# Will this change to a Trainium2 kernel pass its check?

The kernel runs 3 model parts in a row (pe, gru, lumina) on the 8 cores of one Trainium2 chip. It is written with Tile and Bass and kept as a source tree under src/, which a build step joins into one file. The check builds it, runs it in the instruction-level simulator with the race detector on, and compares the outputs with a reference. The source before the change passes.

## The change

~~~diff
--- a/src/common/banks.py
+++ b/src/common/banks.py
@@ -39,6 +39,7 @@
     ("l_score", (0, 1, 2), "l_att", "l_att", ()),
     ("l_max", (3, 4, 6), "l_att", "l_att", ()),
     ("l_out", (3, 4, 5), "l_att", "l_att", ("l_max",)),
+    ("l_turn", (0, 1), "l_att", "l_att", ("l_score",)),
     ("l_row", (7, 2), "l_att", "l_att", ("l_score",)),
     ("warm_att", (7,), "l_att", "l_att", ("l_row",)),
     ("early", (7,), "l_att", "l_att", ("l_row", "warm_att")),
--- a/src/common/softmax.py
+++ b/src/common/softmax.py
@@ -42,18 +42,9 @@
     k.act.after(*probs_free)
     ring.read[u] = (k.act, k.act.mark(nc.scalar.activation(out=probs, in_=ps, func=ACT.Exp, scale=scale)))
     return ring.read[u][1]
-def value_unit(k, out, values, probs, probs_mark, first, last):
-    k.pe.after(k.act, probs_mark)
-    return k.pe.mark(k.nc.tensor.matmul(out, lhsT=values, rhs=probs, start=first, stop=last))
 def weigh_unit(k, out, values, probs, mark, first, last):
     k.pe.after(k.act, mark)
     for t in range(out.shape[1]):
         inst = k.nc.tensor.matmul(out[:, t], lhsT=probs[:, t * P : (t + 1) * P], rhs=values, start=first and t == 0, stop=last, skip_group_check=True)
     return inst
-def halves(odd):
-    return (slice(64, 128), slice(0, 64)) if odd else (slice(0, 64), slice(64, 128))
-def log(k, out, sums):
-    return k.nc.scalar.activation(out=out, in_=sums, func=ACT.Ln)
-def inverse(k, out, logs):
-    return k.nc.scalar.activation(out=out, in_=logs, func=ACT.Exp, scale=-1.0)
 
--- a/src/lumina/attention.py
+++ b/src/lumina/attention.py
@@ -1,10 +1,11 @@
 from src.common import banks, softmax
 from src.common.names import ACT, AXIS, P
 from src.lumina.config import HEADS, SCALE, TILES, TOKENS
-BANKS_MAX, BANKS_ROW, BANKS_SCORE, BANKS_OUT = (banks.of(n) for n in ("l_max", "l_row", "l_score", "l_out"))
-def run(k, turns, v, beside, idle, spare):
+BANKS_MAX, BANKS_ROW, BANKS_SCORE, BANKS_OUT, BANKS_TURN = (banks.of(n) for n in ("l_max", "l_row", "l_score", "l_out", "l_turn"))
+EACH = 65
+def run(k, turns, v, beside, spare):
     nc, sb = k.nc, k.sb
-    maxima, rows, probs, done = {}, {}, {}, {}
+    maxima, rows, probs, divided = {}, {}, {}, {}
     turns[2].hold(k.pe)
     for h in range(HEADS):
         ps = sb.bank(BANKS_MAX[h])
@@ -35,22 +36,22 @@
     for h in range(HEADS):
         k.pe.after(k.dve, spared if h == HEADS - 1 else maxima[h])
         beside(h)
+        out = sb.bank(BANKS_OUT[h])[:, 0 : TILES * EACH].rearrange("p (t e) -> p t e", e=EACH)
         for t in range(TILES):
-            done[h] = softmax.value_unit(k, sb.bank(BANKS_OUT[h])[:, 0:TOKENS], sb.l_va[:, t, h], sb.l_PT[:, h, t], probs[h], t == 0, t == TILES - 1)
-    idle()
+            inst = softmax.weigh_unit(k, out, sb.l_va[:, t, h, 0:EACH], sb.l_PT[:, h, t], probs[h], t == 0, t == TILES - 1)
+        k.dve.after(k.pe, k.pe.mark(inst))
+        rec = sb.l_rec[:, h]
+        k.dve.chain(nc.vector.reciprocal(rec, out[:, :, 64]))
+        divided[h] = k.dve.mark(nc.vector.tensor_mul(sb.l_mixt[:, :, 64 * h : 64 * h + 64], out[:, :, 0:64], rec.unsqueeze(2).broadcast_to([P, TILES, 64])))
     mixed = {}
-    for group in ((0, 1), (2,)):
-        slot = group[0] // 2
-        for h in group:
-            mine, sums = softmax.halves(h == 1)
-            k.act.after(k.pe, done[h])
-            inst = softmax.log(k, sb.l_lnr[mine, slot], sb.bank(BANKS_OUT[h])[sums, 0:TOKENS])
-        k.act.chain(inst)
-        rows = slice(0, 64 * len(group))
-        k.dve.after(k.act, k.act.mark(softmax.inverse(k, sb.l_rl[rows, slot], sb.l_lnr[rows, slot])))
-        for h in group:
-            mine = softmax.halves(h == 1)[0]
-            k.dve.after(k.pe, done[h])
-            mixed[h] = k.dve.mark(nc.vector.tensor_mul(sb.l_mix[mine, h // 2], sb.bank(BANKS_OUT[h])[mine, 0:TOKENS], sb.l_rl[mine, slot]))
+    for slot, (heads, line, copy) in enumerate((((0, 1), k.act, nc.scalar.copy), ((2,), k.dve, nc.vector.tensor_copy))):
+        rows, cols = slice(0, 64 * len(heads)), slice(64 * heads[0], 64 * heads[-1] + 64)
+        ps = sb.bank_bf(BANKS_TURN[slot])[rows, 0:TOKENS]
+        k.pe.after(k.dve, divided[heads[-1]])
+        for t in range(TILES):
+            inst = nc.tensor.transpose(ps[:, t * P : (t + 1) * P], sb.l_mixt[:, t, cols], sb.k_ident[:, :])
+        line.after(k.pe, k.pe.mark(inst))
+        mark = line.mark(copy(sb.l_mix[rows, slot], ps))
+        mixed |= {h: (line, mark) for h in heads}
     return mixed
 
--- a/src/lumina/enter.py
+++ b/src/lumina/enter.py
@@ -50,6 +50,6 @@
     k.pool.after(k.pool, k.pool.n)
     nc.gpsimd.memset(sb.l_qa[64:128, :, :], 0.0)
     k.pool.chain(nc.gpsimd.memset(sb.l_ka[64:128, :, :], 1.0))
-    k.pool.chain(nc.gpsimd.memset(sb.l_va[:, :, :, :], 1.0))
+    k.pool.chain(nc.gpsimd.memset(sb.l_va[:, :, :, 64:65], 1.0))
     return k.pool.mark(nc.gpsimd.memset(sb.l_w_o[64:128, 1], 0.0))
 
--- a/src/lumina/layer.py
+++ b/src/lumina/layer.py
@@ -20,8 +20,7 @@
     def make(self):
         self.mark = self.turn()
 def weigh_heads(k, turns, v, early, spare):
-    mixed = attention.run(k, turns, v, early.seed, early.make, spare)
-    early.keep()
+    mixed = attention.run(k, turns, v, early.seed, spare)
     output.partials(k, mixed)
     return mixed
 def middle(k, x, idle, fill):
--- a/src/lumina/output.py
+++ b/src/lumina/output.py
@@ -13,7 +13,7 @@
         if m >= 4 and chunk == 0:
             k.pe.after(*spreads[m - 4])
         for h in ((0, 1), (2,))[chunk]:
-            k.pe.after(k.dve, mixed[h])
+            k.pe.after(*mixed[h])
         w = sb.l_w_o[:, chunk, m * P : (m + 1) * P]
         return nc.tensor.matmul(banks_of(m), lhsT=w, rhs=sb.l_mix[:, chunk], start=chunk == 0, stop=chunk == 1)
     for m in range(4):
--- a/src/lumina/plan.py
+++ b/src/lumina/plan.py
@@ -45,10 +45,10 @@
     ("l_t2", V0 + 29184, (P, 3, 256), BF, "l_qkv", "l_qkv"),
     ("l_qa", W_DN + 19456, (P, 3, 256), BF, "gru", "l_att"),
     ("l_ka", W_DN + 20992, (P, 3, 256), BF, "gru", "l_att"),
-    ("l_va", W_DN + 22528, (P, 2, 3, 128), BF, "gru", "l_att"),
+    ("l_va", W_DN + 22528, (P, 2, 3, 66), BF, "gru", "l_att"),
     ("l_PT", V0 + 35328, (P, 3, 2, 256), BF, "l_att", "l_att"),
-    ("l_lnr", V0 + 38400, (P, 2, 256), F32, "l_att", "l_att"),
-    ("l_rl", V0 + 40448, (P, 2, 256), F32, "l_att", "l_att"),
+    ("l_mixt", V0 + 38400, (P, 2, 192), BF, "l_att", "l_att"),
+    ("l_rec", V0 + 40448, (P, 3, 2), F32, "l_att", "l_att"),
     ("l_m2", V0 + 42496, (P, 6), BF, "l_att", "l_att"),
     ("l_mix", V0 + 42528, (P, 2, 256), BF, "l_in", "l_wo"),
     ("l_send", V0 + 43552, (P, 8, 12, 32), BF, "l_wo", "l_down"),
--- a/src/lumina/project.py
+++ b/src/lumina/project.py
@@ -45,10 +45,7 @@
     nc, sb = k.nc, k.sb
     ps = sb.bank(BANKS_V[t])[:, 0:192]
     k.act.after(k.pe, mark)
-    for head in range(3):
-        at = 64 * (head % 2)
-        inst = nc.scalar.copy(sb.l_va[:, t, head, at : at + 64], ps[:, 64 * head : 64 * head + 64])
-    return k.act.mark(inst)
+    return k.act.mark(nc.scalar.copy(sb.l_va[:, t, :, 0:64], ps.rearrange("p (h f) -> p h f", f=64)))
 def turn(k, i, mark):
     return rope.add(k, mark, BANKS[i], TOKENS, k.sb.l_t1[:, i], k.sb.l_t2[:, i], packs(k)[i][1])
 def angled(k, i, normed):
--- a/src/schedule.py
+++ b/src/schedule.py
@@ -45,11 +45,13 @@
         early, shifted, early_rows = gru.Early(k, g), [], []
         k.pe.after(k.pool, blanked)
         mixed = lumina.weigh_heads(k, turns, v, early, lambda: mlp.output_chunk(k, y, 7, seventh.ps, seventh.mark))
-        sixth = mlp.LateChunk(k, 6, banks.of("down_late"), [(k.dve, mixed[2])])
+        sixth = mlp.LateChunk(k, 6, banks.of("down_late"), [mixed[2]])
         def send_early():
             free = (k.act, k.act.n), (k.dve, k.dve.n)
+            early.make()
+            early.keep()
+            sixth.some(8)
             mark = early.rows()
-            sixth.some(16)
             shifted.append(mlp_of_lumina.shift_columns(k, free))
             k.pe.after(*mark)
             early_rows.append(mark)
~~~

## Review

The diff moves the lumina attention output from a log-and-exp normalisation to a transposed one. What does src/lumina/attention.py look like before the change, and what orders its banks and tiles?

~~~text
$ cat -n src/lumina/attention.py | sed -n '1,60p'
1	from src.common import banks, softmax
2	from src.common.names import ACT, AXIS, P
3	from src.lumina.config import HEADS, SCALE, TILES, TOKENS
4	BANKS_MAX, BANKS_ROW, BANKS_SCORE, BANKS_OUT = (banks.of(n) for n in ("l_max", "l_row", "l_score", "l_out"))
5	def run(k, turns, v, beside, idle, spare):
6	    nc, sb = k.nc, k.sb
7	    maxima, rows, probs, done = {}, {}, {}, {}
8	    turns[2].hold(k.pe)
9	    for h in range(HEADS):
10	        ps = sb.bank(BANKS_MAX[h])
11	        for t in range(TILES):
12	            inst = nc.tensor.matmul(ps[:, t * TOKENS : (t + 1) * TOKENS], lhsT=sb.l_qa[:, h, t * P : (t + 1) * P], rhs=sb.l_ka[:, h], start=True, stop=True)
13	        k.dve.after(k.pe, k.pe.mark(inst))
14	        maxima[h] = k.dve.mark(nc.vector.reduce_max(out=sb.l_m2[:, 2 * h : 2 * h + 2], in_=ps.rearrange("p (t n) -> p t n", t=TILES), axis=AXIS.X))
15	    ring = softmax.Pass(BANKS_ROW)
16	    def row(h):
17	        copier = (k.act, k.act, k.dve)[h]
18	        rows[h] = copier, softmax.max_rows(k, sb.l_m2[:, 2 * h : 2 * h + 2], maxima[h], TILES, ring, sb.l_qa[64:65, h], copier)
19	    def score(h):
20	        ps = sb.bank(BANKS_SCORE[h])
21	        k.pe.after(*rows[h])
22	        for t in range(TILES):
23	            inst = nc.tensor.matmul(ps[:, t * TOKENS : (t + 1) * TOKENS], lhsT=sb.l_ka[:, h, t * P : (t + 1) * P], rhs=sb.l_qa[:, h], start=True, stop=True)
24	        k.act.after(k.pe, k.pe.mark(inst))
25	        probs[h] = k.act.mark(nc.scalar.activation(out=sb.l_PT[:, h].rearrange("p t n -> p (t n)"), in_=ps, func=ACT.Exp, scale=SCALE))
26	    k.pe.after(k.act, v)
27	    row(0)
28	    row(1)
29	    score(0)
30	    row(2)
31	    spare()
32	    spared = k.dve.n
33	    score(1)
34	    score(2)
35	    for h in range(HEADS):
36	        k.pe.after(k.dve, spared if h == HEADS - 1 else maxima[h])
37	        beside(h)
38	        for t in range(TILES):
39	            done[h] = softmax.value_unit(k, sb.bank(BANKS_OUT[h])[:, 0:TOKENS], sb.l_va[:, t, h], sb.l_PT[:, h, t], probs[h], t == 0, t == TILES - 1)
40	    idle()
41	    mixed = {}
42	    for group in ((0, 1), (2,)):
43	        slot = group[0] // 2
44	        for h in group:
45	            mine, sums = softmax.halves(h == 1)
46	            k.act.after(k.pe, done[h])
47	            inst = softmax.log(k, sb.l_lnr[mine, slot], sb.bank(BANKS_OUT[h])[sums, 0:TOKENS])
48	        k.act.chain(inst)
49	        rows = slice(0, 64 * len(group))
50	        k.dve.after(k.act, k.act.mark(softmax.inverse(k, sb.l_rl[rows, slot], sb.l_lnr[rows, slot])))
51	        for h in group:
52	            mine = softmax.halves(h == 1)[0]
53	            k.dve.after(k.pe, done[h])
54	            mixed[h] = k.dve.mark(nc.vector.tensor_mul(sb.l_mix[mine, h // 2], sb.bank(BANKS_OUT[h])[mine, 0:TOKENS], sb.l_rl[mine, slot]))
55	    return mixed
~~~

The diff adds the bank entry l_turn on banks 0 and 1 sharing with l_score. What do the entries of src/common/banks.py say, and how is sharing checked?

~~~text
$ cat -n src/common/banks.py | sed -n '1,80p'
1	from src.common.stages import STAGES
2	ROWS = (
3	    ("tile", (0, 1), "start", "qkv", ()),
4	    ("q", (2,), "start", "qkv", ()),
5	    ("k", (3,), "start", "qkv", ()),
6	    ("pair", (4, 5), "start", "qkv", ()),
7	    ("v", (6,), "start", "qkv", ()),
8	    ("spare", (7,), "start", "qkv", ()),
9	    ("max", (0, 1, 2), "att", "att", ()),
10	    ("max_first", (1, 2, 3, 4), "att", "att", ("max",)),
11	    ("score", (3, 4, 5), "att", "att", ("max_first",)),
12	    ("out", (6, 7), "att", "att", ()),
13	    ("own", (1, 2), "att", "att", ("max", "max_first")),
14	    ("wo0", (0,), "att", "att", ("max",)),
15	    ("norm0", (1, 2), "att", "att", ("max", "max_first", "own")),
16	    ("wo1", (0,), "wo", "wo", ()),
17	    ("norm1", (1, 2), "wo", "wo", ()),
18	    ("up0", (3, 4, 0, 1), "wo", "up", ("wo1", "norm1")),
19	    ("wo2", (5,), "wo", "wo", ()),
20	    ("norm2", (6, 7), "wo", "wo", ()),
21	    ("up", (2, 5, 6, 7), "up", "up", ()),
22	    ("down", (0, 1, 2, 3), "down", "down", ()),
23	    ("rows0", (4, 7), "gru_out", "gru_out", ()),
24	    ("gate_rx", (0, 1), "gru", "gru", ()),
25	    ("gate_z", (2, 3), "gru", "gru", ()),
26	    ("gate_h", (4,), "gru", "gru", ()),
27	    ("state", (5, 6), "down", "gru", ()),
28	    ("warm_gru", (7,), "gru", "gru", ()),
29	    ("shift", (7, 3), "gru", "gru", ("gate_z", "warm_gru")),
30	    ("angles", (1,), "gru", "gru", ("gate_rx",)),
31	    ("late", (1, 3), "gru", "gru_out", ("gate_rx", "gate_z", "shift", "angles")),
32	    ("norm_x", (0, 2), "gru_out", "l_in", ()),
33	    ("rows1_late", (5,), "gru_out", "l_in", ()),
34	    ("down_last", (5,), "l_in", "l_qkv", ("rows1_late",)),
35	    ("warm_in", (3,), "l_in", "l_in", ()),
36	    ("pack", (0, 1, 2), "l_qkv", "l_qkv", ()),
37	    ("mean", (3, 4), "l_qkv", "l_qkv", ()),
38	    ("l_v", (6, 7), "l_qkv", "l_qkv", ()),
39	    ("l_score", (0, 1, 2), "l_att", "l_att", ()),
40	    ("l_max", (3, 4, 6), "l_att", "l_att", ()),
41	    ("l_out", (3, 4, 5), "l_att", "l_att", ("l_max",)),
42	    ("l_row", (7, 2), "l_att", "l_att", ("l_score",)),
43	    ("warm_att", (7,), "l_att", "l_att", ("l_row",)),
44	    ("early", (7,), "l_att", "l_att", ("l_row", "warm_att")),
45	    ("part", (0, 1, 2, 6), "l_wo", "l_wo", ()),
46	    ("sum", (7, 0), "l_wo", "l_wo", ("part",)),
47	    ("rows1_early", (3,), "l_wo", "l_wo", ()),
48	    ("l_norm", (3, 4), "l_wo", "l_wo", ("rows1_early",)),
49	    ("down_late", (5,), "l_wo", "l_wo", ()),
50	    ("shift2", (6,), "l_wo", "l_wo", ("part",)),
51	    ("warm_wo2", (6,), "l_wo", "l_wo", ("part", "shift2")),
52	    ("rows0_late", (7,), "l_wo", "l_wo", ("sum",)),
53	    ("gate", (0, 2, 3, 5), "l_ff", "l_ff", ()),
54	    ("gated", (1, 6, 4, 7), "l_ff", "l_ff", ()),
55	    ("part2", (0, 1, 2, 6), "l_down", "l_down", ()),
56	    ("sum2", (3, 4, 2, 6), "l_down", "l_down", ("part2",)),
57	    ("rows2", (5, 7, 0, 1), "l_down", "l_down", ("part2",)),
58	)
59	def checked(rows):
60	    stage, table = STAGES.index, {}
61	    for i, (name, banks, first, last, _) in enumerate(rows):
62	        for other, others, a, b, _ in rows[:i]:
63	            meet = stage(first) <= stage(b) and stage(a) <= stage(last) and set(banks) & set(others)
64	            assert not meet or other in rows[i][4], (other, name)
65	        table[name] = banks
66	    return table
67	TABLE = checked(ROWS)
68	def of(name):
69	    banks = TABLE[name]
70	    return banks[0] if len(banks) == 1 else banks
~~~

The diff moves early.make and early.keep into send_early. What does src/schedule.py do around that point?

~~~text
$ cat -n src/schedule.py | sed -n '1,80p'
1	from concourse import mybir
2	from src.common import banks, tables
3	from src.common.results import Rows
4	from src.common.sections import passage
5	from src.common.warm import warm
6	from src.gru import layer as gru
7	from src.gru.output import rows as rows_of
8	from src.lumina import enter, fold, project
9	from src.lumina import layer as lumina
10	from src.lumina import mlp as mlp_of_lumina
11	from src.pe import layer as pe
12	from src.pe import mlp
13	def run(k):
14	    with k.tc.manual_schedule(engines={mybir.EngineType.SP}):
15	        stages(k)
16	def stages(k):
17	    sb = k.sb
18	    y0, y0_last, y1 = Rows(k, "y0", 10, 768), Rows(k, "y0_last", 10, 256), Rows(k, "y1", 6, 768)
19	    y2 = [Rows(k, "y2a", 2, 768), Rows(k, "y2b", 2, 768)]
20	    with passage(k, "all", [row[0] for row in sb.rows], (y0, y1), (y0_last, *y2)):
21	        y, entry, angles = pe.run(k)
22	        angles.spread(k)
23	        ones, folded, y0_rows = enter.blank(k), fold.Fold(k), mlp.RowsOf(k, y, banks.of("rows0"))
24	        weights = lumina.Late(k)
25	        g, late = gru.run(k, entry, weights.beside, folded, angles.make)
26	        x, free = enter.norm_and_send(k, g, late, lambda: y0_rows.turn(range(3)))
27	        weights.behind()
28	        folded.scale()
29	        folded.weights()
30	        last = rows_of(k, sb.l_xT[:, 0:6], (k.dve, x), banks.of("rows1_late"), sb.g_y1[:, 1], k.act)
31	        y0_rows.turn(range(3, 6))
32	        wide, narrow = y0_rows.copy(slice(0, 768))
33	        for line, mark in free:
34	            k.pe.after(line, mark)
35	        project.seed(k, folded, (0,))
36	        seventh = mlp.LateChunk(k, 7, banks.of("down_last"), [(k.act, last)])
37	        seventh.some(20)
38	        k.pe.after(k.act, narrow)
39	        project.seed(k, folded, (1,))
40	        blanked = enter.blank_rows(k)
41	        k.x.arrived(k.pool, "nall")
42	        wide_rows, narrow_rows = (0, sb.pe_y0n[:, 0, 0:768], (k.act, wide)), (8, sb.pe_y0n[0:32, 1, 0:768], (k.act, narrow))
43	        k.x.to_first([y0.pieces(k, wide_rows, narrow_rows), y1.pieces(k, (4, sb.g_y1[0:32, 1], (k.act, last)))])
44	        turns, v = project.run(k, folded, angles.mark, ones, seventh.some)
45	        early, shifted, early_rows = gru.Early(k, g), [], []
46	        k.pe.after(k.pool, blanked)
47	        mixed = lumina.weigh_heads(k, turns, v, early, lambda: mlp.output_chunk(k, y, 7, seventh.ps, seventh.mark))
48	        sixth = mlp.LateChunk(k, 6, banks.of("down_late"), [(k.dve, mixed[2])])
49	        def send_early():
50	            free = (k.act, k.act.n), (k.dve, k.dve.n)
51	            mark = early.rows()
52	            sixth.some(16)
53	            shifted.append(mlp_of_lumina.shift_columns(k, free))
54	            k.pe.after(*mark)
55	            early_rows.append(mark)
56	        def send_rows(part, rows, *ready):
57	            k.x.to_first([y2[part].pieces(k, (0, rows, *ready))])
58	            y2[part].sent(k)
59	        x2 = lumina.middle(k, x, send_early, sixth.some)
60	        mlp.output_chunk(k, y, 6, sixth.ps, sixth.mark)
61	        wide, narrow = mlp.late_rows(k, y, banks.of("rows0_late"))
62	        last_rows = (0, sb.pe_y0n[:, 0, 768:1024], (k.act, wide)), (8, sb.pe_y0n[0:32, 1, 768:1024], (k.act, narrow))
63	        k.x.to_first([y0_last.pieces(k, *last_rows), y1.pieces(k, (0, sb.g_y1[0:64, 0], *early_rows))])
64	        y0_last.sent(k)
65	        warm(k, banks.of("warm_wo2"), 10)
66	        tables.use(k, tables.SILU)
67	        for out in (y0, y1):
68	            out.arrived(k, k.sp)
69	        k.x.arrived(k.sp, "h2b")
70	        mlp_of_lumina.run(k, x2, shifted[0], (k.act, narrow), send_rows)
71	        k.x.departed(k.pool, k.x.so_far())
72	    y0.store(k, k.outs[0], slice(0, 768), (k.nc.sync,) * 2)
73	    y1.store(k, k.outs[1])
74	    with passage(k, "wide", (), (y0_last,)):
75	        y0_last.arrived(k, k.sp)
76	    y0_last.store(k, k.outs[0], slice(768, 1024))
77	    with passage(k, "first", (), y2[:1]):
78	        y2[0].arrived(k, k.sp)
79	    y2[0].store(k, k.outs[2], slice(0, 768))
80	    with passage(k, "last", (), y2[1:]):
~~~

src/schedule.py builds gru.Early from src/gru/layer.py, and bank 7 is listed for early, l_row, warm_att, sum and rows0_late. What do seed, make, keep and rows of Early write, and in which bank?

~~~text
$ cat -n src/gru/layer.py | sed -n '1,80p'
1	from src.common import banks, tables
2	from src.common.lines import Batch
3	from src.common.warm import warm
4	from src.gru import load, output, state, steps
5	def prefetch(k, between):
6	    up, first = k.up_done, load.input_weights(k)
7	    between = [(key, [(out, in_)]) for key, out, in_ in between]
8	    for items, mark in ((first[:3], k.wo_done), (first[3:], up[0]), (load.recurrent_weights(k), up[3]), (between, up[7]), (load.output_weights(k), up[7])):
9	        for key, parts in items:
10	            k.stream.pieces(key, parts, [(k.pe, mark), (k.pool, k.x2_moved), (k.dve, k.x2_read)])
11	def small_loads(k, free):
12	    batch = Batch(k.tc, "gru_small")
13	    for line, mark in free:
14	        k.pool.after(line, mark)
15	    load.small(k, batch)
16	    return batch
17	class Entry:
18	    def __init__(self, k, small):
19	        self.k, self.g, self.small, self.blank = k, steps.Steps(), small, state.blank(k)
20	    def chunk(self, c, mark):
21	        if c == 0:
22	            state.first(self.k, self.g, self.small, self.blank)
23	        self.last = mark
24	def run(k, entry, start, fold, angles):
25	    g, late = entry.g, output.Output(k, 2, 1, banks.of("late"))
26	    def seed():
27	        k.pe.after(k.act, fold.rows)
28	        warm(k, banks.of("warm_gru"), 2)
29	        late.seed()
30	    def beside(parts):
31	        return lambda: [part() for part in parts]
32	    fills = {3: (fold.scale, fold.scale), 4: (fold.scale, fold.scale), 5: (fold.scale, fold.keep_shift)}
33	    steps.run(k, g, entry.last, {0: start, 4: beside((angles, fold.shift)), 5: seed}, fills)
34	    tables.use(k, tables.ATTENTION)
35	    return g, late
36	class Early:
37	    def __init__(self, k, g):
38	        self.k, self.g, self.part = k, g, output.Output(k, 0, 2, (banks.of("early"),))
39	    def seed(self, i):
40	        self.part.seed((i,))
41	    def make(self):
42	        self.made = self.part.add(self.g, 0)
43	    def keep(self):
44	        k = self.k
45	        k.act.after(k.pe, self.made)
46	        self.kept = k.act.mark(k.nc.scalar.copy(k.sb.g_yT[:, :, :], self.part.banks[0]))
47	    def rows(self):
48	        k = self.k
49	        return k.act, output.rows(k, k.sb.g_yT[:, :, :], (k.act, self.kept), banks.of("rows1_early"), k.sb.g_y1[:, 0], k.act)
~~~

weigh_heads calls output.partials. Where does src/lumina/output.py write bank 7 and bank 0, and where does the idle callback, send_early, fall?

~~~text
$ cat -n src/lumina/output.py | sed -n '1,75p'
1	from src.common import banks, consts, norm
2	from src.common.names import P
3	from src.common.warm import warm
4	from src.lumina import mod, reduce
5	from src.lumina.config import EPS, GATE_A, KC, OWN, PARTS, TOKENS, WIDTH
6	BANKS, BANKS_SUM, BANKS_NORM, BANK_SPARE = (banks.of(n) for n in ("part", "sum", "l_norm", "warm_wo2"))
7	def partials(k, mixed):
8	    nc, sb = k.nc, k.sb
9	    spreads, banks_of = [], lambda m: sb.bank(BANKS[m % 4])[:, 0:TOKENS]
10	    for i in range(2):
11	        k.stream.wait(k.pe, f"l_w_o{i}")
12	    def product(m, chunk):
13	        if m >= 4 and chunk == 0:
14	            k.pe.after(*spreads[m - 4])
15	        for h in ((0, 1), (2,))[chunk]:
16	            k.pe.after(k.dve, mixed[h])
17	        w = sb.l_w_o[:, chunk, m * P : (m + 1) * P]
18	        return nc.tensor.matmul(banks_of(m), lhsT=w, rhs=sb.l_mix[:, chunk], start=chunk == 0, stop=chunk == 1)
19	    for m in range(4):
20	        product(m, 0)
21	    for m in range(KC):
22	        if m >= 4:
23	            product(m, 0)
24	        mark = k.pe.mark(product(m, 1))
25	        spreads.append(reduce.spread(k, m, banks_of(m), mark))
26	        reduce.send(k, "att", spreads, "nall")
27	def finish(k, x_mark, idle, fill):
28	    nc, sb = k.nc, k.sb
29	    idle()
30	    parts = []
31	    k.dve.after(k.dve, x_mark)
32	    for part, chunks in enumerate(PARTS):
33	        x2 = sb.l_x2[:, chunks]
34	        reduce.gated(k, "att", part, BANKS_SUM[part], GATE_A, x2)
35	        rounded = k.dve.mark(nc.vector.tensor_add(sb.l_x2b[:, chunks], x2, sb.l_xT[:, chunks]))
36	        x2_mark = k.dve.mark(nc.vector.tensor_add(x2, x2, sb.l_xT[:, chunks]))
37	        parts += [(sb.l_x2b[:, m], k.dve, rounded) for m in range(chunks.start, chunks.stop)]
38	    total = norm.sums(k, parts, BANKS_NORM[0], OWN)
39	    def gather(part, mark):
40	        chunks = PARTS[part]
41	        k.pool.after(k.dve, mark)
42	        k.x.gather(f"h2{'ab'[part]}", sb.l_h2all[:, :, chunks].rearrange("p r c t -> p r (c t)"), sb.l_h2[:, chunks].rearrange("p c t -> p (c t)"), (k.pool, "att1"))
43	    steps = norm.split_norm(
44	        k, x2_mark, sb.l_x2[:, :, :], total, sb.l_c[:, :, :], sb.l_sq2[:, :, :], sb.l_rstd[:, 1], sb.l_rstd[:, 0], KC, OWN, WIDTH,
45	        consts.eps(k, EPS), BANKS_NORM, sb.l_h2[:, :, :], sb.l_g2[:, :], PARTS, gather,
46	    )
47	    next(steps)
48	    warm(k, BANK_SPARE, 3)
49	    k.pool.after(k.act, norm.finish(steps))
50	    k.x.gather("root", sb.l_rsall[:, :, :], sb.l_rstd[:, 0])
51	    fill()
52	    return x2_mark
~~~

The diff removes functions from src/common/softmax.py and reuses weigh_unit. What do max_rows, the class Pass and weigh_unit wait for?

~~~text
$ cat -n src/common/softmax.py | sed -n '1,60p'
1	from src.common.names import ACT, AXIS, P
2	class Pass:
3	    def __init__(self, banks):
4	        self.banks, self.count, self.written, self.read = banks, 0, {}, {}
5	    def take(self, k):
6	        u = self.count
7	        self.count += 1
8	        if u >= len(self.banks):
9	            k.pe.after(*self.read[u - len(self.banks)])
10	        return u, self.banks[u % len(self.banks)]
11	def max_unit(k, ring, q, keys, k0, n, out):
12	    nc = k.nc
13	    u, bank = ring.take(k)
14	    ps = k.sb.bank(bank, -(-n // 512))
15	    for at in range(0, n, 512):
16	        m = min(512, n - at)
17	        inst = nc.tensor.matmul(ps[:, at : at + m], lhsT=q, rhs=keys[:, k0 + at : k0 + at + m], start=True, stop=True)
18	    ring.written[u] = k.pe.mark(inst)
19	    k.dve.after(k.pe, ring.written[u])
20	    ring.read[u] = (k.dve, k.dve.mark(nc.vector.reduce_max(out=out, in_=ps[:, 0:n], axis=AXIS.X)))
21	def max_rows(k, m, mark, count, ring, q_row, copier):
22	    nc = k.nc
23	    u, bank = ring.take(k)
24	    ps = k.sb.bank(bank)[:, 0 : count * P]
25	    k.pe.after(k.dve, mark)
26	    for i in range(count):
27	        lhs = m[:, i : i + 1].broadcast_to([P, P])
28	        inst = nc.tensor.matmul(ps[:, i * P : (i + 1) * P], lhsT=lhs, rhs=k.sb.k_minus[:, :], start=True, stop=True)
29	    ring.written[u] = k.pe.mark(inst)
30	    copier.after(k.pe, ring.written[u])
31	    copy = nc.scalar.copy if copier is k.act else nc.vector.tensor_copy
32	    ring.read[u] = (copier, copier.mark(copy(q_row, ps[64:65])))
33	    return ring.read[u][1]
34	def score_unit(k, ring, q, keys, n, scale, probs, probs_free):
35	    nc = k.nc
36	    u, bank = ring.take(k)
37	    ps = k.sb.bank(bank)[:, 0 : len(keys) * n].rearrange("p (t n) -> p t n", n=n)
38	    for t, tile in enumerate(keys):
39	        inst = nc.tensor.matmul(ps[:, t], lhsT=tile, rhs=q, start=True, stop=True)
40	    ring.written[u] = k.pe.mark(inst)
41	    k.act.after(k.pe, ring.written[u])
42	    k.act.after(*probs_free)
43	    ring.read[u] = (k.act, k.act.mark(nc.scalar.activation(out=probs, in_=ps, func=ACT.Exp, scale=scale)))
44	    return ring.read[u][1]
45	def value_unit(k, out, values, probs, probs_mark, first, last):
46	    k.pe.after(k.act, probs_mark)
47	    return k.pe.mark(k.nc.tensor.matmul(out, lhsT=values, rhs=probs, start=first, stop=last))
48	def weigh_unit(k, out, values, probs, mark, first, last):
49	    k.pe.after(k.act, mark)
50	    for t in range(out.shape[1]):
51	        inst = k.nc.tensor.matmul(out[:, t], lhsT=probs[:, t * P : (t + 1) * P], rhs=values, start=first and t == 0, stop=last, skip_group_check=True)
52	    return inst
53	def halves(odd):
54	    return (slice(64, 128), slice(0, 64)) if odd else (slice(0, 64), slice(64, 128))
55	def log(k, out, sums):
56	    return k.nc.scalar.activation(out=out, in_=sums, func=ACT.Ln)
57	def inverse(k, out, logs):
58	    return k.nc.scalar.activation(out=out, in_=logs, func=ACT.Exp, scale=-1.0)
~~~

Those lines open these hazards: bank 1, since product(1, 0) at src/lumina/output.py lines 16 to 20 waits for mixed[0] and mixed[1] and not mixed[2], whose copy reads l_turn slot 1; and bank 7 held by early until after the partials. How do after, mark and chain in src/common/lines.py work?

~~~text
$ cat -n src/common/lines.py | sed -n '1,60p'
1	class Line:
2	    def __init__(self, tc, engine, name):
3	        self.e, self.name = engine, name
4	        self.sem = tc.alloc_semaphore(f"line_{name}")
5	        self.n = 0
6	        self.seen = {}
7	    def mark(self, inst):
8	        inst.then_inc(self.sem, 1)
9	        self.n += 1
10	        return self.n
11	    def chain(self, inst):
12	        value = self.mark(inst)
13	        self.after(self, value)
14	        return value
15	    def after(self, line, value):
16	        if value and self.seen.get(line.name, 0) < value:
17	            self.e.wait_ge(line.sem, value)
18	            self.seen[line.name] = value
19	class Batch:
20	    def __init__(self, tc, name):
21	        self.name, self.sem, self.n = name, tc.alloc_semaphore(f"batch_{name}"), 0
22	    def load(self, engine, out, in_):
23	        engine.dma_start(out=out, in_=in_).then_inc(self.sem, 16)
24	        self.n += 16
25	        return self
26	    def done(self, line):
27	        if line.seen.get(self.name, 0) < self.n:
28	            line.e.wait_ge(self.sem, self.n)
29	            line.seen[self.name] = self.n
~~~

Bank 7 is held by early until keep. What do Output.seed, Output.add and rows in src/gru/output.py read and wait for, now that add comes after the partials?

~~~text
$ cat -n src/gru/output.py | sed -n '1,60p'
1	from src.common.names import P
2	from src.gru.config import FIRST_BLOCK, KC, SEQ
3	PAIR = 2 * SEQ
4	class Output:
5	    def __init__(self, k, first, pairs, banks):
6	        self.k, self.first, self.pairs, self.n, self.each = k, first, pairs, PAIR * pairs, KC // len(banks)
7	        self.banks = [k.sb.bank(bank)[:, 0 : self.each * self.n].rearrange("p (m t) -> p m t", t=self.n) for bank in banks]
8	    def seed(self, parts=(0, 1)):
9	        k, sb, x0 = self.k, self.k.sb, SEQ * FIRST_BLOCK + PAIR * self.first
10	        chunk = [self.banks[m // self.each][:, m % self.each] for m in range(KC)]
11	        for m in range(KC) if 0 in parts else ():
12	            rhs = sb.pe_y0[:, m, x0 : x0 + self.n]
13	            k.nc.tensor.matmul(chunk[m], lhsT=sb.k_ident[:, :], rhs=rhs, start=m % self.each == 0, stop=False, skip_group_check=True)
14	        for m in range(KC) if 1 in parts else ():
15	            lhs = sb.g_b_o[:, m * P : (m + 1) * P]
16	            k.nc.tensor.matmul(chunk[m], lhsT=lhs, rhs=sb.k_ones[0:1, 0 : self.n], start=False, stop=False, skip_group_check=True)
17	        for i in range(8):
18	            k.stream.wait(k.pe, f"g_w_o{i}")
19	    def add(self, g, i):
20	        k, sb = self.k, self.k.sb
21	        last = 2 * (self.first + self.pairs)
22	        for chunks, line, marks in ((range(4), k.act, g.heads), (range(4, KC), k.dve, g.tails)):
23	            k.pe.after(line, marks[last])
24	            for m in range(self.each):
25	                at = (self.each * i + m) * P
26	                for c in chunks:
27	                    lhs = sb.g_w_o[:, c, at : at + P]
28	                    inst = self.product(i, m, lhs, c)
29	        return k.pe.mark(inst)
30	    def product(self, i, m, lhs, c):
31	        at = 64 * self.first + 48
32	        rhs = self.k.sb.g_hT[:, c].rearrange("p s b -> p (s b)")[:, at : at + 64 * self.pairs - 32]
33	        if self.pairs == 2:
34	            rhs = self.k.sb.g_hT[:, c, 1:5].rearrange("p (i s) b -> p i (s b)", i=2)[:, :, 16:48]
35	        return self.k.nc.tensor.matmul(self.banks[i][:, m], lhsT=lhs, rhs=rhs, start=False, stop=c == KC - 1, skip_group_check=True)
36	def rows(k, x, mark, bank, out, line):
37	    n = x.shape[2]
38	    ps = k.sb.bank_bf(bank)[0:n, 0 : KC * P]
39	    k.pe.after(*mark)
40	    for m in range(KC):
41	        inst = k.nc.tensor.transpose(ps[:, m * P : (m + 1) * P], x[:, m], k.sb.k_ident[:, :])
42	    line.after(k.pe, k.pe.mark(inst))
43	    return line.mark((k.nc.scalar.copy if line is k.act else k.nc.vector.tensor_copy)(out[0:n], ps))
~~~

Between attention.run and product(1, 0) the PE passes stream.wait on l_w_o. What does stream.wait in src/ make the PE wait for?

~~~text
$ grep -rnE 'def wait|wait_ge|wait_for|def pieces|def push|STAGES =' src
src/common/stages.py:1:STAGES = ("start", "qkv", "att", "wo", "up", "down", "gru", "gru_out", "l_in", "l_qkv", "l_att", "l_wo", "l_ff", "l_down", "end")
src/common/lines.py:17:            self.e.wait_ge(line.sem, value)
src/common/lines.py:28:            line.e.wait_ge(self.sem, self.n)
src/common/stream.py:8:    def push(self, key, out, in_, free=(), most=LANES):
src/common/stream.py:17:    def pieces(self, key, parts, free=(), most=LANES):
src/common/stream.py:25:    def wait(self, line, key):
src/common/stream.py:33:            line.e.wait_ge(self.sems[lane], value)
src/common/results.py:8:    def pieces(self, k, *pieces):
src/common/exchange.py:42:            line.e.wait_ge(sem, value)
src/common/exchange.py:47:            line.e.wait_ge(sem, value)
src/common/exchange.py:54:                line.e.wait_ge(sem, count)
~~~

The lines show that Line.after waits for one count of one line, and that stream.wait reads lanes at src/common/stream.py line 33. Bank 7 is returned by rows waiting for kept. Does the race detector cover PSUM, according to docs/?

~~~text
$ grep -rnE '[Rr]ace.*(PSUM|psum|detect|bank)|(PSUM|psum).*race' docs
(library or docs, not printed)
~~~

src/common/stream.py line 33 is the wait of the PE on l_w_o. Could that wait stand behind the DVE copy of l_turn slot 1?

~~~text
$ cat -n src/common/stream.py | sed -n '1,40p'
1	LANES = 6
2	class Stream:
3	    def __init__(self, tc, sp):
4	        self.sp = sp
5	        self.sems = [tc.alloc_semaphore(f"stream_{i}") for i in range(LANES)]
6	        self.count = 0
7	        self.at = {}
8	    def push(self, key, out, in_, free=(), most=LANES):
9	        i, lane = self.count, self.count % LANES
10	        if i >= most:
11	            self.arrived(self.sp, i - most)
12	        for line, mark in free:
13	            self.sp.after(line, mark)
14	        self.sp.e.dma_start(out=out, in_=in_).then_inc(self.sems[lane], 16)
15	        self.at[key] = i
16	        self.count += 1
17	    def pieces(self, key, parts, free=(), most=LANES):
18	        for i, (out, in_) in enumerate(parts):
19	            self.push((key, i), out, in_, free, most)
20	        self.at[key] = self.count - 1, len(parts)
21	    def each(self, loads, most, chunks, free=()):
22	        for key, out, in_ in loads:
23	            parts = [(out[:, i : i + chunks], in_[:, i : i + chunks]) for i in range(0, out.shape[1], chunks)]
24	            self.pieces(key, parts, free, most)
25	    def wait(self, line, key):
26	        last, count = self.at[key] if isinstance(self.at[key], tuple) else (self.at[key], 1)
27	        for i in range(max(last - count + 1, last - LANES + 1), last + 1):
28	            self.arrived(line, i)
29	    def arrived(self, line, i):
30	        lane, value = i % LANES, 16 * (i // LANES + 1)
31	        name = f"stream_{lane}"
32	        if line.seen.get(name, 0) < value:
33	            line.e.wait_ge(self.sems[lane], value)
34	            line.seen[name] = value
~~~

docs/trainium-docs/memories/02-psum.md line 206 says that unordered accesses by two engines to one PSUM bank and quadrant are reported whatever their bytes, so PSUM is covered. src/common/stream.py shows a wait on a DMA lane's semaphore alone. Does the check report the unordered pair on bank 1?

## Verdict

1. The change transposes l_mixt into l_turn: bank 0 for heads 0 and 1, copied by ACT, and bank 1 for head 2, copied by DVE. Before, products were divided by DVE straight from banks 3, 4 and 5.
2. BANKS of output.partials is (0, 1, 2, 6). product(0, 0) to product(3, 0) wait for mixed[0] and mixed[1], now the ACT copy of bank 0. mixed[2], the DVE copy out of bank 1, is awaited in product(0, 1), after these four. product(1, 0) writes bank 1 with start=True. Line.after waits for one line's count, the ACT copy does not wait for DVE, and stream.wait watches DMA lanes. Nothing read orders that write after the DVE copy. The table check compares stages l_att and l_wo, so it misses this.
3. Closed: scores in banks 0 and 1 are read before weigh_unit passes probs[h]; bank 7 returns through Early.rows, which waits for kept; rows1_early in bank 3 follows divided.
4. The detector guards PSUM by bank and quadrant, so the pair on bank 1 weighs most and likely fires as a data race.

Forecast: data race.

## The check

~~~text
tile_stack_pe_gru_lumina.py: 47 modules, 2401 lines
E   concourse.bass_interp.WorkerRaceCondition: Worker process crashed during simulation: 1 (exit code 1), 2 (exit code 1), 3 (exit code 1), 4 (exit code 1), 5 (exit code 1), 6 (exit code 1), 7 (exit code 1), 8 (exit code 1)
E   Worker 1 raised bass_rust.PsumBankConflict: PSUM bank conflict (core 0): DVE READ(psum_banks) and the earlier PE WRITE(psum_banks) both use PSUM bank 1, partitions 0-31, and nothing orders them: the earlier instruction is PE instruction #2599 and engine DVE is only synchronized with PE instructions through #2597. Two engines may not access one 2048-byte PSUM bank within the same 32-partition quadrant at the same time, reads included and whether or not their bytes overlap (here partitions 0-127 on PE and 0-63 on DVE): the bank is one single-ported RAM per partition and the hardware does not arbitrate. On trn2 the NEFF runs to completion and NRT reports TRAINIUM_NC_ERROR_TYPE_PSUM_COLLISION (NRT_EXEC_COMPLETED_WITH_ERR, code 1004), a colliding read can return corrupted data and a colliding Activation or DVE write is mostly dropped; measured for every pairing of a PE write, an Activation read or write and a DVE read or write in one block, clean across quadrants and across banks. Order the two with a semaphore wait, or put them on different banks. (neuron-cc's scheduler fences such p
E   Prior Instruction I-5217 :  PE Matmult out=[dt.float32@psum_banks_set+512:[[4096, 128], [1, 256]]] in=[dt.bfloat16@timed_kernel/l_mix_221_set:[[512, 128], [1, 256]], dt.bfloat16@timed_kernel/l_w_o_176_set+128:[[3072, 128], [1, 128]]] start_tensor_calc=True stop_tensor_calc=False tile_size=(128, 128) tile_position=(0, 0)  layer=timed_kernel
E   Current Instruction I-5212 : DVE TensorCopy wait:S[line_pe]>=317 out=[dt.bfloat16@timed_kernel/l_mix_221_set+256:[[512, 64], [1, 256]]] in=[dt.bfloat16@psum_banks_set+1024:[[8192, 64], [1, 256]]]  update:S[line_dve]++1 layer=timed_kernel
E   Prior WRITE AP: PhysicalAccessPattern(ap=[[4096, 128], [1, 256]], offset=512, dtype=dt.float32, dynamic_ap_info=None, memref='psum_banks', memsetref='psum_banks_set', shape_register=None, bass_ap=None)
E   Current READ AP: PhysicalAccessPattern(ap=[[8192, 64], [1, 256]], offset=1024, dtype=dt.bfloat16, dynamic_ap_info=None, memref='psum_banks', memsetref='psum_banks_set', shape_register=None, bass_ap=None)
E   Prior Instruction Traceback:
E     File "test_sim_stack_pe_gru_lumina.py", line 1161, in test_tile_stack_pe_gru_lumina
E       _rtest()
E     File "test_sim_stack_pe_gru_lumina.py", line 867, in test_tile_stack_pe_gru_lumina
E       _ret = tile_stack_pe_gru_lumina_kernel(tc, ins, outs)
E     File "src/main.py:35, in tile_stack_pe_gru_lumina_kernel
E       schedule__run(k)
E     File "src/schedule.py:15, in schedule__run
E       schedule__stages(k)
E     File "src/schedule.py:47, in schedule__stages
E       mixed = lumina_layer__weigh_heads(k, turns, v, early, lambda: pe_mlp__output_chunk(k, y, 7, seventh.ps, seventh.mark))
E     File "src/lumina/layer.py:24, in lumina_layer__weigh_heads
E       lumina_output__partials(k, mixed)
E     File "src/lumina/output.py:20, in lumina_output__partials
E       product(m, 0)
E     File "src/lumina/output.py:18, in product
E       return nc.tensor.matmul(banks_of(m), lhsT=w, rhs=sb.l_mix[:, chunk], start=chunk == 0, stop=chunk == 1)
E   Current Instruction Traceback:
E     File "test_sim_stack_pe_gru_lumina.py", line 1161, in test_tile_stack_pe_gru_lumina
E       _rtest()
E     File "test_sim_stack_pe_gru_lumina.py", line 867, in test_tile_stack_pe_gru_lumina
E       _ret = tile_stack_pe_gru_lumina_kernel(tc, ins, outs)
E     File "src/main.py:35, in tile_stack_pe_gru_lumina_kernel
E       schedule__run(k)
E     File "src/schedule.py:15, in schedule__run
E       schedule__stages(k)
E     File "src/schedule.py:47, in schedule__stages
E       mixed = lumina_layer__weigh_heads(k, turns, v, early, lambda: pe_mlp__output_chunk(k, y, 7, seventh.ps, seventh.mark))
E     File "src/lumina/layer.py:23, in lumina_layer__weigh_heads
E       mixed = lumina_attention__run(k, turns, v, early.seed, spare)
E     File "src/lumina/attention.py:54, in lumina_attention__run
E       mark = line.mark(copy(sb.l_mix[rows, slot], ps))
E   (The other workers' errors are in this exception's `raised`, and on stderr.)
1 failed
~~~

## Finding the cause

The check reported the PSUM bank conflict on bank 1 between the DVE copy at src/lumina/attention.py line 54 and the matmul of product(m, 0) at src/lumina/output.py line 20. Bank 3 is absent from part, and its uses in l_att are l_max and l_out. Does the kernel pass with the second l_turn bank moved to 3?

The message names PSUM bank 1: PE instruction 2599, the first product of chunk 0 into part bank 1 (src/lumina/output.py lines 18 and 20), and the DVE TensorCopy of l_turn slot 1 into l_mix (src/lumina/attention.py line 54). DVE waits for line_pe 317, the transposes, and is synchronised with PE through 2597. The matmul stands behind them on PE, and PE waits there for mixed[0] and mixed[1], the ACT copy of bank 0; the wait for mixed[2] comes in product(0, 1), after the four chunk 0 products. The changed line is ("l_turn", (0, 1), ...) in src/common/banks.py. Bank 3 is free for slot 1: its readers, DVE reduce_max and division of head 0, precede divided[2], for which PE waits before the transposes, and rows1_early reuses it after product(0, 1).

~~~diff
--- a/src/common/banks.py
+++ b/src/common/banks.py
@@ -39,7 +39,7 @@
     ("l_score", (0, 1, 2), "l_att", "l_att", ()),
     ("l_max", (3, 4, 6), "l_att", "l_att", ()),
     ("l_out", (3, 4, 5), "l_att", "l_att", ("l_max",)),
-    ("l_turn", (0, 1), "l_att", "l_att", ("l_score",)),
+    ("l_turn", (0, 3), "l_att", "l_att", ("l_score", "l_max", "l_out")),
     ("l_row", (7, 2), "l_att", "l_att", ("l_score",)),
     ("warm_att", (7,), "l_att", "l_att", ("l_row",)),
     ("early", (7,), "l_att", "l_att", ("l_row", "warm_att")),
~~~

The conflict on bank 1 should be gone, since the DVE copy then reads bank 3 while PE fills banks 0, 1, 2 and 6. The check likely passes; the remaining doubt is the older users of the bytes of l_mixt, l_rec and l_mix, which were not traced.

~~~text
tile_stack_pe_gru_lumina.py: 47 modules, 2401 lines
Relative error of output 0 in the simulator: 2.944e-03
Relative error of output 1 in the simulator: 4.072e-03
Relative error of output 2 in the simulator: 4.547e-03
1 passed
~~~

## Why

The change put head 2's transposes into l_turn slot 1, PSUM bank 1, from which a DVE copy fills l_mix. In src/lumina/output.py, part also uses bank 1: product(1, 0) writes it after waiting for mixed[0] and mixed[1], both the ACT copy of bank 0. The wait for mixed[2], the DVE copy, comes only in product(0, 1). The check raised PsumBankConflict on bank 1 between these two accesses. With slot 1 moved to bank 3, the sole edit, the check passed; an earlier wait for mixed[2] was not tried.

In these runs, the DVE read that fills l_mix for head 2 failed from bank 1, which PE's chunk 0 products write before the wait for mixed[2], and held from banks outside part's 0, 1, 2 and 6: bank 5 before the change, bank 3 in the passing version.

Read before the verdict: src/lumina/attention.py:1-60, src/common/banks.py:1-80, src/schedule.py:1-80, src/gru/layer.py:1-80, src/lumina/output.py:1-75, src/common/softmax.py:1-60, src/common/lines.py:1-60, src/gru/output.py:1-60, src/common/stream.py:1-40.
